# Will this change to a Trainium2 kernel pass its check?

The kernel runs 3 model parts in a row (bitnet, griffin, tinyllama) on the 8 cores of one Trainium2 chip. It is written with Tile and Bass and kept as a source tree under src/, which a build step joins into one file. The check builds it, runs it in the instruction-level simulator with the race detector on, and compares the outputs with a reference. The source before the change passes.

## The change

~~~diff
--- a/src/bitnet/attention.py
+++ b/src/bitnet/attention.py
@@ -45,8 +45,11 @@
         nmx, total, inv = (sm[:, j, 5 * self.c + self.i : 5 * self.c + self.i + 1] for j in range(3))
         nc.vector.reduce_max(nmx, s, axis=self.k.X, negate=True)
         nc.scalar.activation(self.p, s, ACT.Exp, bias=nmx, accum_out=total)
-        nc.vector.reciprocal(inv, total)
-        nc.gpsimd.tensor_scalar_mul(self.p, self.p, inv)
+        self.sums = total, inv
+    def normalize(self):
+        total, inv = self.sums
+        self.k.nc.vector.reciprocal(inv, total)
+        self.k.nc.gpsimd.tensor_scalar_mul(self.p, self.p, inv)
     def turn(self):
         nc, a = self.k.nc, self.k.arena
         ps = a.bank("tp", (OWN, 4, OWN), BF16)
@@ -75,6 +78,8 @@
         if step < len(tiles):
             tiles[step].scores()
             tiles[step].softmax()
+        if 0 <= step - 1 < len(tiles):
+            tiles[step - 1].normalize()
         if 0 <= step - LAG_TURN < len(tiles):
             tiles[step - LAG_TURN].turn()
         if 0 <= step - LAG_MIX:
@@ -82,7 +87,7 @@
             tiles[done].mix()
             if done % 5 == 4:
                 c = done // 5
-                landed.append(k.landing.data(c, 8 * MIX))
+                landed.append(k.landing.data(f"b_mix{c}", 8 * MIX))
                 by_core = landed[c].rearrange("p (r n) -> p r n", r=8)
                 k.exchange.gather((by_core, k.arena[f"b_mix{c}"][:], "R p n -> S p R n"))
     return landed
--- a/src/bitnet/mlp.py
+++ b/src/bitnet/mlp.py
@@ -1,6 +1,6 @@
 from src.bitnet.config import D, EPS, FFC, FFR, KC, MAIN, OWN, REM0, TC
 from src.common.layout import chunks, in_blocks, in_runs, own_columns
-from src.common.mm import ACT, chain, side_by_side
+from src.common.mm import ACT, chain
 from src.common.norms import rstd_from_sums
 from src.common.sums import added, partial
 def load(k):
@@ -11,10 +11,15 @@
         k.stream.load(a["b_wgu"][:, 16:, j, :], in_blocks(w[REM0:, :]), packet=2 * FFC)
 def load_down(k):
     a, w = k.arena, k.ins["bitnet_w_down"]
-    k.nc.gpsimd.memset(a["b_wdr"][:32, :], 0.0)
+    k.nc.gpsimd.memset(a["b_wdr"][:], 0.0)
     for m in range(3):
         k.stream.load(a["b_wd"][:, m, :], w[m * 128 : (m + 1) * 128, :])
     k.stream.load(a["b_wdr"][16:64, :], w[384:FFC, :])
+def pair_up(k):
+    for j in range(2):
+        k.nc.gpsimd.tensor_copy(k.arena["b_wgur"][:, :, j, :], k.arena["b_wgu"][:, :, j, FFC - 64 :])
+    for c in range(2):
+        k.nc.gpsimd.memset(k.arena[f"b_hidr{c}"][64:, :], 0.0)
 def scales(k, c, sums):
     nc, a = k.nc, k.arena
     ps = a.bank("misc", (128, 512))
@@ -34,7 +39,7 @@
     nc.vector.tensor_mul(r3, r3, rs)
 def gated(k, dst, c, turn, gate, up, n):
     nc, a = k.nc, k.arena
-    relu, act = (a["b_gated"][:n, turn % 3, j, :] for j in range(2))
+    relu, act = (a["b_gated"][:n, turn % 2, j, :] for j in range(2))
     nc.scalar.activation(relu, gate, ACT.Relu)
     nc.vector.tensor_mul(act, relu, up)
     nc.vector.tensor_mul(relu, relu, a[f"b_r3{c}"][:n, 1, :])
@@ -46,24 +51,22 @@
     def group(m):
         gate, up = (a.bank("acc", (128, TC)) for _ in range(2))
         for j, ps in enumerate((gate, up)):
-            chain(nc, ps[:], ((w[:, i, j, m * 128 : (m + 1) * 128], rhs[i]) for i in range(KC)))
+            last = chain(nc, ps[:], ((w[:, i, j, m * 128 : (m + 1) * 128], rhs[i]) for i in range(KC)))
         if m == 0:
             scales(k, c, sums)
+            k.stream.hold(last)
         gated(k, a[f"b_hid{c}"][:, m, :], c, m, gate[:], up[:], 128)
     def last():
         ps = a.bank("acc", (128, TC))
-        side_by_side(
-            nc,
-            [ps[64 * j : 64 * j + 64, :] for j in range(2)],
-            [[(w[:, i, j, FFC - 64 : FFC], rhs[i]) for j in range(2)] for i in range(KC)],
-        )
+        pairs = a["b_wgur"][:].rearrange("p i j n -> p i (j n)")
+        chain(nc, ps[:], ((pairs[:, i, :], rhs[i]) for i in range(KC)))
         up = a["b_gated"][64:128, 0, 1, :]
         nc.scalar.copy(up, ps[64:128, :])
         relu, act = a["b_gated"][:64, 0, 0, :], a["b_gated"][:64, 1, 0, :]
         nc.scalar.activation(relu, ps[:64, :], ACT.Relu)
         nc.vector.tensor_mul(act, relu, up)
         nc.vector.tensor_mul(relu, relu, a[f"b_r3{c}"][:64, 1, :])
-        nc.vector.tensor_mul(a[f"b_hidr{c}"][:], act, relu)
+        nc.vector.tensor_mul(a[f"b_hidr{c}"][:64], act, relu)
     return [lambda m=m: group(m) for m in range(3)] + [last]
 def down(k, c):
     a = k.arena
@@ -72,10 +75,10 @@
         return [(w[:, m, cols], hid[:, m, :]) for m in range(3)] + [(wr[:, cols], hidr[:])]
     main = lambda g: terms(slice(g // 2 * MAIN + g % 2, g // 2 * MAIN + MAIN, 2))
     rest = lambda g: terms(slice(REM0 + g * 128, REM0 + (g + 1) * 128))
-    part, partr = a[f"b_part{c}"], a[f"b_partr{c}"]
+    part, partr = a["b_part"], a["b_partr"]
     partial(k, part[:], 16, main)
     partial(k, partr[:], 4, rest)
-    landed = k.landing.data(c, 16 * TC + 8 * OWN)
+    landed = k.landing.data(f"b_sum{c}", 16 * TC + 8 * OWN)
     by_core = lambda ap: ap.rearrange("p (s n) -> p s n", s=8)
     k.exchange.scatter(
         (by_core(landed[:, : 16 * TC]), by_core(part[:]), "R p S n -> S p R n"),
@@ -84,8 +87,8 @@
     return landed
 def finish(k, c, landed):
     nc, a = k.nc, k.arena
-    ps = added(k, landed[:, : 16 * TC], 2)
-    nc.vector.tensor_add(a[f"b_y{c}"][:], ps[:].rearrange("p (m t) -> p m t", m=2), a[f"b_x1{c}"][:])
-    ps = added(k, landed[:, 16 * TC :], 1)
-    nc.vector.tensor_add(a[f"b_yr{c}"][:], ps[:], a[f"b_x1r{c}"][:])
+    rest = added(k, landed[:, 16 * TC :], 1)
+    main = added(k, landed[:, : 16 * TC], 2)
+    nc.vector.tensor_add(a[f"b_y{c}"][:], main[:].rearrange("p (m t) -> p m t", m=2), a[f"b_x1{c}"][:])
+    nc.vector.tensor_add(a[f"b_yr{c}"][:], rest[:], a[f"b_x1r{c}"][:])
 
--- a/src/bitnet/plan.py
+++ b/src/bitnet/plan.py
@@ -34,14 +34,17 @@
         Buf("b_xrr", (128, 2 * OWN), BF16, B_QKV, B_WO),
         Buf("b_wgu", (128, KC, 2, FFC), BF16, B_QKV, B_MLP),
         Buf("b_wd", (128, 3, D), BF16, B_QKV, B_MLP),
-        Buf("b_wdr", (64, D), BF16, B_QKV, B_MLP),
-        Buf("b_gated", (128, 3, 2, TC), F32, B_MLP, B_MLP),
+        Buf("b_wdr", (128, D), BF16, B_QKV, B_MLP),
+        Buf("b_wgur", (128, KC, 2, 64), BF16, B_ATT, B_MLP),
+        Buf("b_gated", (128, 2, 2, TC), F32, B_MLP, B_MLP),
+        Buf("b_part", (128, 8 * 2 * TC), BF16, B_MLP, G_IN),
+        Buf("b_partr", (128, 8 * OWN), BF16, B_MLP, G_IN),
     ]
     for c in "01":
         out += [
             Buf("b_mix" + c, (128, MIX), BF16, B_ATT, B_MLP),
-            Buf("b_x1" + c, (128, 2, TC), F32, B_WO, B_DOWN),
-            Buf("b_x1r" + c, (128, OWN), F32, B_WO, B_DOWN),
+            Buf("b_x1" + c, (128, 2, TC), F32, B_WO, G_IN),
+            Buf("b_x1r" + c, (128, OWN), F32, B_WO, G_IN),
             Buf("b_sq" + c, (128, 2, TC), BF16, B_WO, B_MLP),
             Buf("b_sqr" + c, (128, OWN), BF16, B_WO, B_MLP),
             Buf("b_xg" + c, (128, 2, TC), BF16, B_WO, B_DOWN),
@@ -49,9 +52,7 @@
             Buf("b_st" + c, (1, TC + OWN), F32, B_WO, B_DOWN),
             Buf("b_r3" + c, (128, 2, TC), F32, B_MLP, B_MLP),
             Buf("b_hid" + c, (128, 3, TC), BF16, B_MLP, B_MLP),
-            Buf("b_hidr" + c, (64, TC), BF16, B_MLP, B_MLP),
-            Buf("b_part" + c, (128, 8 * 2 * TC), BF16, B_MLP, G_IN),
-            Buf("b_partr" + c, (128, 8 * OWN), BF16, B_MLP, G_IN),
+            Buf("b_hidr" + c, (128, TC), BF16, B_ATT, B_MLP),
             Buf("b_y" + c, (128, 2, TC), BF16, B_MLP, G_MLP),
             Buf("b_yr" + c, (128, OWN), BF16, B_MLP, G_IN),
             Buf("b_ytok" + c, (OWN, 2, MAIN), BF16, B_DOWN, G_GATE),
--- a/src/bitnet/proj.py
+++ b/src/bitnet/proj.py
@@ -35,7 +35,7 @@
     nc.vector.tensor_scalar_mul(a[f"b_xgr{c}"][:], x1r[:], k.rows.col("b_gmr"))
 def hand_out(k, c):
     nc, a = k.nc, k.arena
-    landed = k.landing.data(c, 16 * TC + 8 * OWN)
+    landed = k.landing.data(f"b_x1{c}", 16 * TC + 8 * OWN)
     k.exchange.gather(
         share(landed[:, : 16 * TC], a[f"b_xg{c}"][:]),
         (landed[:, 16 * TC :].rearrange("p (r t) -> p r t", r=8), a[f"b_xgr{c}"][:], "R p t -> S p R t"),
--- a/src/common/arena.py
+++ b/src/common/arena.py
@@ -44,10 +44,14 @@
         self.bufs = {b.name: b for b in bufs}
         assert len(self.bufs) == len(bufs), "two buffers share a name"
         self.offsets = place(bufs)
-        self.tiles = {}
+        self.tiles, self.stage = {}, 0
+    def enter(self, stage):
+        assert stage > self.stage
+        self.stage = stage
     def __getitem__(self, name):
+        b = self.bufs[name]
+        assert b.first <= self.stage <= b.last, f"{name}: stages {b.first} to {b.last}, used in {self.stage}"
         if name not in self.tiles:
-            b = self.bufs[name]
             self.tiles[name] = self.sbuf.tile(list(b.shape), b.dtype, name=name, offset=self.offsets[name])
         return self.tiles[name]
     def bank(self, tag, shape, dtype=mybir.dt.float32):
--- a/src/common/landing.py
+++ b/src/common/landing.py
@@ -2,22 +2,23 @@
 from src.common.consts import ALWAYS
 from src.common.cores import BF16, F32
 SLOT = 3200
-SLOTS = 3
 STATS = 240
+SLOTS = {
+    "b_mix0": "a0", "b_x10": "a1", "b_sum0": "a2", "g_x0": "a0", "g_u0": "a1", "g_ts0": "a2", "g_x10": "a0", "g_sum0": "a1",
+    "b_mix1": "b0", "b_x11": "b1", "b_sum1": "b0", "g_x1": "b1", "g_u1": "b0", "g_ts1": "a1", "g_x11": "b0", "g_sum1": "b1",
+    "t_x": "b0", "t_mix": "b1", "t_y": "b0",
+}
 def buffers():
-    out = [Buf(f"l_data{c}{s}", (128, SLOT), BF16, *ALWAYS) for c in range(2) for s in range(SLOTS)]
+    out = [Buf("l_" + s, (128, SLOT), BF16, *ALWAYS) for s in sorted(set(SLOTS.values()))]
     return out + [Buf(f"l_stat{c}{s}", (8, STATS), F32, *ALWAYS) for c in range(2) for s in range(2)]
 class Landing:
     def __init__(self, k):
         self.k, self.turn = k, {}
     def aps(self):
         return [self.k.arena[b.name][:] for b in buffers()]
-    def data(self, c, width):
-        return self._next("data", c, SLOTS)[:, :width]
+    def data(self, name, width):
+        return self.k.arena["l_" + SLOTS[name]][:, :width]
     def stats(self, c, width):
-        return self._next("stat", c, 2)[:, :width]
-    def _next(self, kind, c, slots):
-        turn = self.turn.get((kind, c), -1) + 1
-        self.turn[kind, c] = turn
-        return self.k.arena[f"l_{kind}{c}{turn % slots}"]
+        turn = self.turn[c] = self.turn.get(c, -1) + 1
+        return self.k.arena[f"l_stat{c}{turn % 2}"][:, :width]
 
--- a/src/common/mm.py
+++ b/src/common/mm.py
@@ -4,7 +4,8 @@
 def chain(nc, out, terms):
     terms = list(terms)
     for i, (lhsT, rhs) in enumerate(terms):
-        nc.tensor.matmul(out, lhsT=lhsT, rhs=rhs, start=i == 0, stop=i == len(terms) - 1)
+        last = nc.tensor.matmul(out, lhsT=lhsT, rhs=rhs, start=i == 0, stop=i == len(terms) - 1)
+    return last
 def side_by_side(nc, outs, steps):
     steps = list(steps)
     for i, terms in enumerate(steps):
--- a/src/common/norms.py
+++ b/src/common/norms.py
@@ -1,9 +1,15 @@
-from src.common.mm import ACT, ALU, chain
+from src.common.arena import Buf
+from src.common.consts import ALWAYS
+from src.common.cores import F32
+from src.common.mm import ALU, chain
+from src.common.rsqrt import rsqrt
+def buffers():
+    return [Buf("n_mean", (128, 160), F32, *ALWAYS), Buf("n_step", (128, 160), F32, *ALWAYS)]
 def rstd_from_sums(k, out, sums, width, eps):
-    nc = k.nc
-    nc.vector.tensor_scalar(out, sums, 1.0 / width, eps, op0=ALU.mult, op1=ALU.add)
-    nc.scalar.activation(out, out, ACT.Sqrt)
-    nc.vector.reciprocal(out, out)
+    p, n = out.shape
+    mean, step = (k.arena[b][:p, :n] for b in ("n_mean", "n_step"))
+    k.nc.vector.tensor_scalar(mean, sums, 1.0 / width, eps, op0=ALU.mult, op1=ALU.add)
+    rsqrt(k, out, mean, step)
 def own_sums(k, row, squares):
     nc = k.nc
     ps, at = k.arena.bank("misc", (1, 512)), 0
--- /dev/null
+++ b/src/common/rsqrt.py
@@ -0,0 +1,14 @@
+from concourse import mybir
+from src.common.mm import ALU
+GUESS = 0x5F3759DF
+STEPS = 4
+def rsqrt(k, y, x, t):
+    nc = k.nc
+    bits = lambda ap: ap.bitcast(mybir.dt.int32)
+    nc.vector.tensor_scalar(bits(t), bits(x), 1, None, op0=ALU.logical_shift_right)
+    nc.vector.tensor_scalar(bits(y), bits(t), -1, GUESS, op0=ALU.mult, op1=ALU.add)
+    for _ in range(STEPS):
+        nc.vector.scalar_tensor_tensor(t, y, -0.5, y, op0=ALU.mult, op1=ALU.mult)
+        nc.vector.tensor_mul(t, t, x)
+        nc.vector.scalar_tensor_tensor(y, t, 1.5, y, op0=ALU.add, op1=ALU.mult)
+
--- a/src/common/stream.py
+++ b/src/common/stream.py
@@ -1,9 +1,17 @@
+from concourse import mybir
+SYNC = mybir.DependencyInfo(mybir.DependencyClass.Sync, mybir.DependencyReason.DATA)
 PACKET = 512
 class Stream:
     def __init__(self, k):
-        self.k = k
+        self.k, self.gate = k, None
+    def hold(self, until):
+        self.gate = until
     def load(self, dst, src, packet=PACKET):
-        return self.k.nc.sync.dma_start(out=dst, in_=src, max_dma_last_dim=packet)
+        load = self.k.nc.sync.dma_start(out=dst, in_=src, max_dma_last_dim=packet)
+        if self.gate is not None:
+            self.k.tc.add_manual_dep(load.ins, self.gate.ins.name, SYNC, reason="loads wait for an exchange")
+            self.gate = None
+        return load
     def small(self, dst, src):
         return self.k.nc.gpsimd.dma_start(out=dst, in_=src)
     def store(self, out, tile):
--- a/src/griffin/gates.py
+++ b/src/griffin/gates.py
@@ -25,22 +25,23 @@
             nc.scalar.activation(
                 a[f"g_{name}{c}"][:, m, :], ps[:], ACT.Tanh, bias=h[:, bias + m : bias + m + 1], scale=0.5
             )
-    for m in range(2):
-        recur(k, c, m)
-    ts = k.landing.data(c, 16 * n)
+    recur(k, c)
+    ts = k.landing.data(f"g_ts{c}", 16 * n)
     k.exchange.gather(share(ts, a[f"g_ts{c}"][:]))
     return ts
-def recur(k, c, m):
+def recur(k, c):
     nc, a = k.nc, k.arena
-    keep, feed, root, trail, u = (a[f"g_{x}{c}"][:, m, :] for x in ("tr", "ti", "root", "trail", "uc"))
-    s = a["g_half"][:, m : m + 1]
-    nc.scalar.activation(keep, keep, ACT.Exp, bias=s, scale=s)
-    nc.vector.scalar_tensor_tensor(root, keep, -1.0, keep, op0=ALU.mult, op1=ALU.mult)
-    nc.vector.tensor_scalar(root, root, 0.25, 0.25, op0=ALU.mult, op1=ALU.add)
-    nc.scalar.activation(root, root, ACT.Sqrt)
-    nc.vector.scalar_tensor_tensor(feed, feed, 1.0, u, op0=ALU.add, op1=ALU.mult)
-    nc.vector.tensor_mul(feed, feed, root)
-    first = 0.0 if c == 0 else a[f"g_trail{c - 1}"][:, m, -1:]
-    nc.vector.tensor_tensor_scan(trail, keep, feed, first, op0=ALU.mult, op1=ALU.add)
-    nc.vector.tensor_mul(a[f"g_ts{c}"][:, m, :], trail, a[f"g_side{c}"][:, m, :])
+    keep, feed, root, trail, u = (a[f"g_{x}{c}"] for x in ("tr", "ti", "root", "trail", "uc"))
+    for m in range(2):
+        s = a["g_half"][:, m : m + 1]
+        nc.scalar.activation(keep[:, m, :], keep[:, m, :], ACT.Exp, bias=s, scale=s)
+    nc.vector.scalar_tensor_tensor(root[:], keep[:], -1.0, keep[:], op0=ALU.mult, op1=ALU.mult)
+    nc.vector.tensor_scalar(root[:], root[:], 0.25, 0.25, op0=ALU.mult, op1=ALU.add)
+    nc.scalar.activation(root[:], root[:], ACT.Sqrt)
+    nc.vector.scalar_tensor_tensor(feed[:], feed[:], 1.0, u[:], op0=ALU.add, op1=ALU.mult)
+    nc.vector.tensor_mul(feed[:], feed[:], root[:])
+    for m in range(2):
+        first = 0.0 if c == 0 else a[f"g_trail{c - 1}"][:, m, -1:]
+        nc.vector.tensor_tensor_scan(trail[:, m, :], keep[:, m, :], feed[:, m, :], first, op0=ALU.mult, op1=ALU.add)
+    nc.vector.tensor_mul(a[f"g_ts{c}"][:], trail[:], a[f"g_side{c}"][:])
 
--- a/src/griffin/handover.py
+++ b/src/griffin/handover.py
@@ -7,7 +7,7 @@
     y, xg, sq, st = (a[f"{x}{c}"] for x in ("b_y", "g_xg", "g_sq", "g_st"))
     for m in range(2):
         nc.vector.tensor_scalar_mul(xg[:, m, :], y[:, m, :n], k.rows.col("g_g_a", m))
-    landed = k.landing.data(c, 16 * n)
+    landed = k.landing.data(f"g_x{c}", 16 * n)
     k.exchange.gather(share(landed, xg[:]))
     nc.scalar.activation(sq[:], y[:, :, :n], ACT.Square)
     own_sums(k, st[:], [[sq[:, m, :] for m in range(2)]])
--- a/src/griffin/inputs.py
+++ b/src/griffin/inputs.py
@@ -23,7 +23,7 @@
         u = a["g_u"][:, m, TAPS - 1 + t0 : TAPS - 1 + t0 + n]
         nc.scalar.activation(u, tmp, ACT.Identity, bias=k.rows.col("g_b_u", m))
         convolve(k, c, m)
-    u = k.landing.data(c, 16 * n)
+    u = k.landing.data(f"g_u{c}", 16 * n)
     k.exchange.gather(share(u, a[f"g_ub{c}"][:]))
     return u
 def convolve(k, c, m):
--- a/src/griffin/mlp.py
+++ b/src/griffin/mlp.py
@@ -13,7 +13,7 @@
     nc, a, n = k.nc, k.arena, CHUNKS[c][1]
     w, x, rs = a["g_wgu"], chunks(landed, n), a[f"g_rs2{c}"]
     def group(m):
-        gate, up = (a["g_gated"][:, m % 3, j, :n] for j in range(2))
+        gate, up = (a["g_gated"][:, m % 2, j, :n] for j in range(2))
         for j, dst in enumerate((gate, up)):
             ps = a.bank("acc", (128, n))
             chain(nc, ps[:], ((w[:, i, j, m * 128 : (m + 1) * 128], x[i]) for i in range(KC)))
@@ -30,7 +30,7 @@
         cols = slice(g // 2 * MAIN + g % 2, g // 2 * MAIN + MAIN, 2)
         return [(w[:, m, cols], hid[:, m, :]) for m in range(FFC // 128)]
     partial(k, part[:], 16, terms)
-    landed = k.landing.data(c, 16 * n)
+    landed = k.landing.data(f"g_sum{c}", 16 * n)
     by_core = lambda ap: ap.rearrange("p (s n) -> p s n", s=8)
     k.exchange.scatter((by_core(landed), by_core(part[:]), "R p S n -> S p R n"))
     return landed
--- a/src/griffin/plan.py
+++ b/src/griffin/plan.py
@@ -5,14 +5,16 @@
 VECTORS = ("g_a", "b_y", "b_u", "rate", "b_r", "b_i", "b_o", "g_m")
 def buffers():
     out = [
-        Buf("g_wyu", (128, KC, 2, MAIN), BF16, B_WO, G_GATE),
-        Buf("g_wri", (128, KC, 2, MAIN), BF16, B_WO, G_WO),
-        Buf("g_wo", (128, KC, MAIN), BF16, B_WO, G_MLP),
-        Buf("g_wgu", (128, KC, 2, FFC), BF16, B_DOWN, G_DOWN),
+        Buf("g_wyu", (128, KC, 2, MAIN), BF16, B_MLP, G_GATE),
+        Buf("g_wri", (128, KC, 2, MAIN), BF16, B_MLP, G_WO),
+        Buf("g_wo", (128, KC, MAIN), BF16, B_MLP, G_MLP),
+        Buf("g_wgu", (128, KC, 2, FFC), BF16, B_MLP, G_DOWN),
         Buf("g_wd", (128, FFC // 128, D), BF16, B_DOWN, G_DOWN),
         Buf("g_u", (128, 2, TAPS - 1 + TOKENS), F32, B_DOWN, G_GATE),
-        Buf("g_half", (128, 8), F32, B_DOWN, G_WO),
-        Buf("g_gated", (128, 3, 2, CHUNKS[0][1]), F32, G_MLP, G_DOWN),
+        Buf("g_half", (128, 8), F32, B_WO, G_WO),
+        Buf("g_gated", (128, 2, 2, CHUNKS[0][1]), F32, G_MLP, G_DOWN),
+        Buf("g_part0", (128, 8 * 2 * CHUNKS[0][1]), BF16, G_MLP, T_QKV),
+        Buf("g_part1", (128, 8 * 2 * CHUNKS[1][1]), BF16, G_MLP, T_QKV),
     ]
     for c, (_, n) in enumerate(CHUNKS):
         c = str(c)
@@ -35,7 +37,6 @@
             Buf("g_x1" + c, (128, 2, n), F32, G_WO, G_DOWN),
             Buf("g_x1g" + c, (128, 2, n), BF16, G_WO, G_DOWN),
             Buf("g_hid" + c, (128, FFC // 128, n), BF16, G_MLP, G_DOWN),
-            Buf("g_part" + c, (128, 8 * 2 * n), BF16, G_MLP, T_QKV),
             Buf("g_y" + c, (128, 2, n), BF16, G_DOWN, T_WO),
             Buf("g_ytok" + c, (80, 2, MAIN), BF16, G_DOWN, T_WO),
         ]
--- a/src/griffin/proj.py
+++ b/src/griffin/proj.py
@@ -14,7 +14,7 @@
             x1[:, m, :], ps[:], col("g_b_o", m), a[f"b_y{c}"][:, m, :n], op0=ALU.add, op1=ALU.add
         )
         nc.scalar.activation(x1g[:, m, :], x1[:, m, :], ACT.Copy, scale=col("g_g_m", m))
-    landed = k.landing.data(c, 16 * n)
+    landed = k.landing.data(f"g_x1{c}", 16 * n)
     k.exchange.gather(share(landed, x1g[:]))
     sq, st = a[f"g_sq{c}"], a[f"g_st2{c}"]
     nc.scalar.activation(sq[:], x1[:], ACT.Square)
--- a/src/schedule.py
+++ b/src/schedule.py
@@ -7,7 +7,7 @@
 from src.bitnet import proj as b_proj
 from src.bitnet import qkv as b_qkv
 from src.bitnet import rotary as b_rot
-from src.common import consts, landing
+from src.common import consts, landing, norms, stages
 from src.common.cores import Cores
 from src.common.exchange import Exchange
 from src.common.rows import Rows
@@ -28,7 +28,7 @@
 ENGINE = mybir.EngineType
 ORDERED = {ENGINE.PE, ENGINE.Activation, ENGINE.DVE, ENGINE.Pool, ENGINE.SP}
 def buffers(rows):
-    own = consts.buffers() + rows.buffers() + landing.buffers()
+    own = consts.buffers() + rows.buffers() + landing.buffers() + norms.buffers()
     return own + b_plan.buffers() + g_plan.buffers() + t_plan.buffers()
 def vectors():
     rows = Rows()
@@ -65,43 +65,52 @@
     b_qkv.trade(k, kv)
     b_rot.query_tables(k)
     b_qkv.q(k)
+    k.arena.enter(stages.B_ATT)
     mixes = b_att.attention(k)
+    k.arena.enter(stages.B_WO)
     k.rows.turn(k)
     b_inputs.residual(k)
     return mixes
 def bitnet_mlp(k, mixes):
-    for load in (g_in.load, g_gates.load, g_proj.load, t_cache.load_keys):
-        load(k)
+    b_mlp.pair_up(k)
+    g_gates.constants(k)
     x1, y, out = [], {}, {}
     for c in range(2):
         b_proj.project(k, c, mixes[c])
         x1.append(b_proj.hand_out(k, c))
+    k.arena.enter(stages.B_MLP)
     def down(c):
         y[c] = b_mlp.down(k, c)
     def finish(c):
         b_mlp.finish(k, c, y[c])
         out[c] = g_hand.hand_over(k, c)
-    weave(b_mlp.gate_up(k, 0, *x1[0]), (4, [lambda: down(0)]))
+    def load():
+        for part in (g_in.load, g_gates.load, g_proj.load, g_mlp.load):
+            part(k)
+    weave(b_mlp.gate_up(k, 0, *x1[0]), (1, [load]), (4, [lambda: down(0)]))
     weave(b_mlp.gate_up(k, 1, *x1[1]), (2, [lambda: finish(0)]), (4, [lambda: down(1)]))
+    k.arena.enter(stages.B_DOWN)
     b_out.output(k, 0)
-    g_mlp.load(k)
+    t_cache.load_keys(k)
     g_mlp.load_down(k)
-    g_gates.constants(k)
+    t_cache.load_values(k)
     t_rot.matrices(k)
     t_rot.mask(k)
     return out, lambda: finish(1)
 def griffin(k, x, finish_bitnet):
     u, ts, x1, y = {}, {}, {}, {}
+    k.arena.enter(stages.G_IN)
     u[0] = g_in.u_branch(k, 0, *x[0])
     g_in.side_branch(k, 0, x[0][0])
     finish_bitnet()
     t_cache.turn_keys(k, 0, 32)
     b_out.output(k, 1)
+    k.arena.enter(stages.G_GATE)
     ts[0] = g_gates.gates(k, 0, u[0])
     u[1] = g_in.u_branch(k, 1, *x[1])
     g_in.side_branch(k, 1, x[1][0])
     t_cache.turn_keys(k, 32, 60)
-    t_cache.load_rest(k)
+    k.arena.enter(stages.G_WO)
     t_cache.load_weights(k)
     k.outputs.store(0)
     x1[0] = g_proj.project(k, 0, ts[0])
@@ -112,8 +121,10 @@
         g_mlp.finish(k, c, y[c])
     def down(c):
         y[c] = g_mlp.down(k, c)
+    k.arena.enter(stages.G_MLP)
     weave(g_mlp.gate_up(k, 0, *x1[0]), (2, [project]))
     weave(g_mlp.gate_up(k, 1, *x1[1]), (4, [lambda: down(1), lambda: down(0)]))
+    k.arena.enter(stages.G_DOWN)
     finish(1)
     out = t_qkv.hand_over(k)
     finish(0)
@@ -121,10 +132,14 @@
         g_out.output(k, c)
     return out
 def tinyllama(k, x, sums):
+    k.arena.enter(stages.T_QKV)
     t_qkv.project(k, x, sums)
     t_qkv.turn(k)
+    k.arena.enter(stages.T_ATT)
     banks, new = t_att.scores(k)
     t_att.maxima(k, banks, new)
     t_att.weights(k, banks, new)
-    t_out.output(k, t_att.mix(k))
+    mixes = t_att.mix(k)
+    k.arena.enter(stages.T_WO)
+    t_out.output(k, mixes)
 
--- a/src/tinyllama/attention.py
+++ b/src/tinyllama/attention.py
@@ -99,7 +99,7 @@
     for g in range(2):
         src = lambda ap: ap.rearrange("p n (h g) -> p h n g", g=2)[:, :, :, g]
         nc.vector.tensor_mul(a["t_mix"][64 * g : 64 * g + 64], src(odd[:]), src(rec[:]))
-    landed = k.landing.data(1, 8 * COLS // 2)
+    landed = k.landing.data("t_mix", 8 * COLS // 2)
     k.exchange.gather((landed.rearrange("p (r n) -> p r n", r=8), a["t_mix"][:].rearrange("p h n -> p (h n)"), "R p n -> S p R n"))
     return landed
 
--- a/src/tinyllama/cache.py
+++ b/src/tinyllama/cache.py
@@ -9,10 +9,10 @@
     k.stream.load(a["t_wq"][:], in_runs(k.ins["tinyllama_w_q"], KC))
     for j, name in enumerate(("k", "v")):
         k.stream.load(a["t_wkv"][:, :, 64 * j : 64 * j + 64], in_runs(k.ins["tinyllama_w_" + name], KC))
-def load_rest(k):
+    k.stream.load(a["t_wo"][:], in_blocks(k.ins["tinyllama_w_o"]))
+def load_values(k):
     a = k.arena
     k.stream.load(a["t_vc"][:], k.ins["tinyllama_v_past"].rearrange("n o (p c) e -> p (n o) c e", c=BLOCKS), packet=640)
-    k.stream.load(a["t_wo"][:], in_blocks(k.ins["tinyllama_w_o"]))
 def turn_keys(k, lo, hi):
     nc, a = k.nc, k.arena
     keys = a["t_kc"][:].rearrange("p n c e -> p (n c e)")
--- a/src/tinyllama/output.py
+++ b/src/tinyllama/output.py
@@ -21,7 +21,7 @@
         nc.tensor.transpose(ps[:, m * 128 : (m + 1) * 128], y[:, m, :], a["c_ident"][:])
     for m in range(2):
         nc.scalar.copy(own_columns(tok[:], m), ps[:, m * 128 : (m + 1) * 128])
-    every = k.landing.data(1, 8 * MAIN)[:SEQS]
+    every = k.landing.data("t_y", 8 * MAIN)[:SEQS]
     k.exchange.gather((every.rearrange("p (r f) -> p r f", r=8), tok[:], "R p f -> S p R f"))
     k.stream.store(k.outs[2][:, :], every)
 
--- a/src/tinyllama/plan.py
+++ b/src/tinyllama/plan.py
@@ -1,13 +1,13 @@
 from src.common.arena import Buf
 from src.common.cores import BF16, F32
-from src.common.stages import B_DOWN, B_WO, G_DOWN, G_GATE, G_IN, G_WO, T_ATT, T_QKV, T_WO
+from src.common.stages import B_DOWN, G_DOWN, G_GATE, G_IN, G_WO, T_ATT, T_QKV, T_WO
 from src.tinyllama.config import BLOCKS, COLS, DH, GROUPS, KC, MAIN, OWN, SEQS
 def buffers():
     return [
         Buf("t_wq", (128, KC, GROUPS * DH), BF16, G_WO, T_QKV),
         Buf("t_wkv", (128, KC, 2 * DH), BF16, G_WO, T_QKV),
-        Buf("t_kc", (128, OWN, BLOCKS, DH), BF16, B_WO, G_GATE),
-        Buf("t_vc", (128, OWN, BLOCKS, DH), BF16, G_WO, T_ATT),
+        Buf("t_kc", (128, OWN, BLOCKS, DH), BF16, B_DOWN, G_GATE),
+        Buf("t_vc", (128, OWN, BLOCKS, DH), BF16, B_DOWN, T_ATT),
         Buf("t_kT", (128, OWN * BLOCKS // 2, 128), BF16, G_IN, T_ATT),
         Buf("t_wo", (128, KC, MAIN), BF16, G_WO, T_WO),
         Buf("t_rot", (128, 2, 128), BF16, B_DOWN, T_QKV),
--- a/src/tinyllama/qkv.py
+++ b/src/tinyllama/qkv.py
@@ -11,7 +11,7 @@
     y, sq = a["g_y1"][:, :, at : at + SEQS], a["t_sq"]
     for m in range(2):
         nc.vector.tensor_scalar_mul(a["t_xg"][:, m, :], y[:, m, :], k.rows.col("t_g_a", m))
-    landed = k.landing.data(1, 16 * SEQS)
+    landed = k.landing.data("t_x", 16 * SEQS)
     k.exchange.gather(share(landed, a["t_xg"][:]))
     nc.scalar.activation(sq[:], y, ACT.Square)
     own_sums(k, a["t_st"][:], [[sq[:, m, :] for m in range(2)]])
~~~

## Review

The diff replaces rotating landing slots with a fixed table, adds stage assertions in the arena, and merges b_part0 and b_part1 into one tile b_part. The first question is which lines of src/ call landing, exchange and bank, so that a hazard can be followed to its writer and reader.

~~~text
$ grep -rnE 'landing|exchange|\.bank\(|def added|def partial|added\(|partial\(' src
src/main.py:5:from src.common.landing import Landing
src/main.py:33:        k.rows.k, k.stream, k.landing, k.outputs = k, Stream(k), Landing(k), Outputs(k, 2)
src/griffin/gates.py:23:            ps = a.bank("acc", (128, n))
src/griffin/gates.py:30:    ts = k.landing.data(c, 16 * n)
src/griffin/gates.py:31:    k.exchange.gather(share(ts, a[f"g_ts{c}"][:]))
src/griffin/proj.py:11:        ps = a.bank("acc", (128, n))
src/griffin/proj.py:17:    landed = k.landing.data(c, 16 * n)
src/griffin/proj.py:18:    k.exchange.gather(share(landed, x1g[:]))
src/griffin/handover.py:10:    landed = k.landing.data(c, 16 * n)
src/griffin/handover.py:11:    k.exchange.gather(share(landed, xg[:]))
src/griffin/output.py:6:    k.exchange.to_first(*k.outputs.moves(1, tok, t0))
src/griffin/inputs.py:11:    ps = a.bank("acc", (128, n))
src/griffin/inputs.py:26:    u = k.landing.data(c, 16 * n)
src/griffin/inputs.py:27:    k.exchange.gather(share(u, a[f"g_ub{c}"][:]))
src/griffin/mlp.py:18:            ps = a.bank("acc", (128, n))
src/griffin/mlp.py:32:    partial(k, part[:], 16, terms)
src/griffin/mlp.py:33:    landed = k.landing.data(c, 16 * n)
src/griffin/mlp.py:35:    k.exchange.scatter((by_core(landed), by_core(part[:]), "R p S n -> S p R n"))
src/griffin/mlp.py:39:    ps = added(k, landed, 2)
src/schedule.py:10:from src.common import consts, landing
src/schedule.py:12:from src.common.exchange import Exchange
src/schedule.py:31:    own = consts.buffers() + rows.buffers() + landing.buffers()
src/schedule.py:47:        with Exchange(k, k.landing.aps() + b_plan.landings(k) + k.outputs.aps()) as k.exchange:
src/common/sums.py:4:def partial(k, dst, groups, terms):
src/common/sums.py:10:        ps = k.arena.bank("acc", (128, per * n))
src/common/sums.py:18:def added(k, landed, groups):
src/common/sums.py:22:    ps = k.arena.bank("acc", (128, width))
src/common/outputs.py:13:        ps = a.bank("tp", (tile, tiles, 256), BF16)
src/common/rows.py:39:        ps = a.bank("tp", (128, 2, 32), BF16)
src/common/exchange.py:10:    def __init__(self, k, landings):
src/common/exchange.py:11:        self.k, self.landings, self.pending = k, landings, []
src/common/exchange.py:13:        self.scope = self.k.tc.collective(replica_groups=GROUP, shared_outs=self.landings, sems=2 * SETS)
src/common/norms.py:9:    ps, at = k.arena.bank("misc", (1, 512)), 0
src/common/norms.py:16:    rows = k.landing.stats(c, row.shape[-1])
src/common/norms.py:17:    k.exchange.gather((rows, row, "R p n -> S (R p) n"))
src/common/norms.py:20:    ps = k.arena.bank("misc", (128, 512))
src/tinyllama/output.py:12:        ps = a.bank("acc", (128, SEQS))
src/tinyllama/output.py:19:    ps = a.bank("tp", (SEQS, MAIN), BF16)
src/tinyllama/output.py:24:    every = k.landing.data(1, 8 * MAIN)[:SEQS]
src/tinyllama/output.py:25:    k.exchange.gather((every.rearrange("p (r f) -> p r f", r=8), tok[:], "R p f -> S p R f"))
(86 lines in all)
~~~

The list places the exchange in src/common/exchange.py, where line 13 passes self.landings as shared_outs with sems=2 * SETS; it did not show the stage names, and the output is cut at 40 of 86 lines. From that line: how are the semaphores of an exchange picked, and who increments and waits?

~~~text
$ cat -n src/common/exchange.py | sed -n '1,75p'
1	from concourse import mybir
2	from concourse.libnrt import ArmIdentity, get_dma_mask_from_physical
3	from src.common.cores import CORES, GROUP
4	POOL = [mybir.EngineType.Pool]
5	SETS = 40
6	UNSETTLED = 3
7	ENGINES = 8
8	PHYSICAL = {(arm.node_id_4, arm.logical): int(arm) % 128 for arm in (ArmIdentity(i, n=512) for i in range(512))}
9	class Exchange:
10	    def __init__(self, k, landings):
11	        self.k, self.landings, self.pending = k, landings, []
12	    def __enter__(self):
13	        self.scope = self.k.tc.collective(replica_groups=GROUP, shared_outs=self.landings, sems=2 * SETS)
14	        self.cc = self.scope.__enter__()
15	        self.free = list(zip(self.cc.sems[::2], self.cc.sems[1::2]))
16	        return self
17	    def __exit__(self, *error):
18	        if error[0] is None:
19	            self._settle(0)
20	        return self.scope.__exit__(*error)
21	    def _settle(self, keep):
22	        while len(self.pending) > keep:
23	            sem, count, sources = self.pending.pop(0)
24	            self.cc.wait_inc(sem, count, acquire_for_writing=sources, block_collective=True)
25	    def _sent(self, read, count, sources):
26	        self.pending.append((read, count, sources))
27	        self._settle(UNSETTLED)
28	    def gather(self, *moves):
29	        self._broadcast(moves, "repeat")
30	    def scatter(self, *moves):
31	        self._broadcast(moves, "rearrange")
32	    def _broadcast(self, moves, kind):
33	        (sem, read), total, sources = self.free.pop(0), 0, []
34	        for dst, src, pattern, *plain in moves:
35	            total += self.cc.remote_dma_broadcast_einops(dst, src, remote_sem=sem, local_sem=read, **{kind: pattern})
36	            sources += plain or [src]
37	        self.cc.wait_inc(sem, total, acquire=[m[0] for m in moves])
38	        self._sent(read, self.k.nc.gpsimd.remote_dma_broadcast_local_sem_inc * len(moves), sources)
39	    def to_sibling(self, *moves):
40	        sem, read = self.free.pop(0)
41	        for arm in self.k.tc.SwitchCoreId(POOL, n=128):
42	            self._send(arm, arm.pa.phys ^ 1, sem, read, moves)
43	        self._sent(read, ENGINES * len(moves), [m[1] for m in moves])
44	        self.cc.wait_inc(sem, ENGINES * len(moves), acquire=[m[0] for m in moves])
45	    def to_first(self, *moves):
46	        sem, read = self.free.pop(0)
47	        for arm in self.k.tc.SwitchCoreId(POOL, n=512):
48	            rank = arm.logical % CORES
49	            first = PHYSICAL[arm.node_id_4, arm.logical - rank]
50	            self._send(arm, first, sem, read, [(dst(rank), src) for dst, src in moves])
51	            if rank == 0:
52	                total = ENGINES * len(moves) * CORES
53	                self.cc.wait_inc(sem, total, acquire=[dst(r) for dst, _ in moves for r in range(CORES)])
54	        self._sent(read, ENGINES * len(moves), [m[1] for m in moves])
55	    def _send(self, arm, target, sem, read, moves):
56	        for dst, src in moves:
57	            self.cc.remote_dma(
58	                dst,
59	                src,
60	                remote_sem=sem,
61	                local_sem=read,
62	                pid=target % CORES,
63	                routing_id=arm.pa.rid,
64	                dma_engine_mask=engines(arm.pa.phys, target),
65	            )
66	def engines(src, dst):
67	    mask = get_dma_mask_from_physical(src, dst)
68	    while mask.bit_count() > ENGINES:
69	        mask &= mask - 1
70	    return mask
~~~

Exchange gives each call its own semaphore pair, announces a broadcast's arrivals at line 37 with a wait_inc that acquires the destinations, and delays the source wait until UNSETTLED = 3 later sends are pending (lines 21-27). Hazards: b_part rewritten before its scatter is settled; landing slots rewritten by a remote core; stage assertions; placement; hold; bank order in finish. Where does the library define wait_inc and its acquire_for_writing rule?

~~~text
$ grep -rnE 'acquire_for_writing|def collective|block_collective|shared_outs' lib/concourse
(library or docs, not printed)
~~~

The grep pointed to lib/concourse/tile.py lines 607 to 734 for the collective scope and its wait_inc. From exchange.py line 24: which program order does the library demand between a send, its source wait and a later writer of the source?

~~~text
$ cat -n lib/concourse/tile.py | sed -n '598,677p'
(library or docs, not printed)
~~~

The norms grep hits at lines 16 and 17 show a stats gather; how many sends stand in norms.py, and what surrounds them?

~~~text
$ cat -n src/common/norms.py | sed -n '1,30p'
1	from src.common.mm import ACT, ALU, chain
2	def rstd_from_sums(k, out, sums, width, eps):
3	    nc = k.nc
4	    nc.vector.tensor_scalar(out, sums, 1.0 / width, eps, op0=ALU.mult, op1=ALU.add)
5	    nc.scalar.activation(out, out, ACT.Sqrt)
6	    nc.vector.reciprocal(out, out)
7	def own_sums(k, row, squares):
8	    nc = k.nc
9	    ps, at = k.arena.bank("misc", (1, 512)), 0
10	    for group in squares:
11	        m = group[0].shape[-1]
12	        chain(nc, ps[:, at : at + m], [(k.arena["c_ones"][:, 0:1], sq) for sq in group])
13	        at += m
14	    nc.vector.tensor_copy(row, ps[:, :at])
15	def share_sums(k, c, row):
16	    rows = k.landing.stats(c, row.shape[-1])
17	    k.exchange.gather((rows, row, "R p n -> S (R p) n"))
18	    return rows
19	def rstd_of_rows(k, out, rows, width, eps):
20	    ps = k.arena.bank("misc", (128, 512))
21	    n = rows.shape[-1]
22	    k.nc.tensor.matmul(ps[:, :n], lhsT=k.arena["c_ones8"][:], rhs=rows, start=True, stop=True)
23	    rstd_from_sums(k, out, ps[:, :n], width, eps)
~~~

The tile.py lines showed that Tile by itself gives a later writer of the source of a send with local_sem no wait for its completion; the kernel has to announce that with wait_inc on the slot, naming the source in acquire_for_writing. norms.py showed one send in share_sums at line 17 and none in own_sums. From the b_part hunk: which sends does griffin/handover.py trace inside finish(0)?

~~~text
$ cat -n src/griffin/handover.py | sed -n '1,30p'
1	from src.common.layout import share
2	from src.common.mm import ACT
3	from src.common.norms import own_sums, share_sums
4	from src.griffin.config import CHUNKS
5	def hand_over(k, c):
6	    nc, a, n = k.nc, k.arena, CHUNKS[c][1]
7	    y, xg, sq, st = (a[f"{x}{c}"] for x in ("b_y", "g_xg", "g_sq", "g_st"))
8	    for m in range(2):
9	        nc.vector.tensor_scalar_mul(xg[:, m, :], y[:, m, :n], k.rows.col("g_g_a", m))
10	    landed = k.landing.data(c, 16 * n)
11	    k.exchange.gather(share(landed, xg[:]))
12	    nc.scalar.activation(sq[:], y[:, :, :n], ACT.Square)
13	    own_sums(k, st[:], [[sq[:, m, :] for m in range(2)]])
14	    return landed, share_sums(k, c, st[:])
~~~

handover.py shows two sends: the gather at line 11 and share_sums at line 14. If these are the sends between scatter(0) and the second partial, pending holds three and scatter(0) is unsettled. Next in src/schedule.py, from the weave hunk: in which order does weave trace down(0), finish(0) and down(1), and which queues must keep their order?

~~~text
$ cat -n src/schedule.py | sed -n '28,107p'
28	ENGINE = mybir.EngineType
29	ORDERED = {ENGINE.PE, ENGINE.Activation, ENGINE.DVE, ENGINE.Pool, ENGINE.SP}
30	def buffers(rows):
31	    own = consts.buffers() + rows.buffers() + landing.buffers()
32	    return own + b_plan.buffers() + g_plan.buffers() + t_plan.buffers()
33	def vectors():
34	    rows = Rows()
35	    for add in (b_plan.rows, g_plan.rows, t_plan.rows):
36	        add(rows)
37	    return rows
38	def run(k):
39	    with k.tc.manual_schedule(engines=ORDERED):
40	        k.rows.load_rows(k, first=True)
41	        b_inputs.load(k)
42	        b_inputs.load_tables(k)
43	        k.cores = Cores(k.nc)
44	        b_qkv.load(k)
45	        b_proj.load(k)
46	        consts.make(k)
47	        with Exchange(k, k.landing.aps() + b_plan.landings(k) + k.outputs.aps()) as k.exchange:
48	            mixes = bitnet_attention(k)
49	            griffin_in = bitnet_mlp(k, mixes)
50	            tinyllama_in = griffin(k, *griffin_in)
51	            tinyllama(k, *tinyllama_in)
52	        k.outputs.store(1)
53	def bitnet_attention(k):
54	    b_inputs.squares(k)
55	    k.rows.turn(k, first=True)
56	    b_inputs.turn(k)
57	    b_att.masks(k)
58	    k.rows.load_rows(k)
59	    b_inputs.load_residual(k)
60	    kv = b_qkv.kv(k)
61	    b_inputs.scale(k)
62	    b_rot.tables(k)
63	    b_mlp.load(k)
64	    b_mlp.load_down(k)
65	    b_qkv.trade(k, kv)
66	    b_rot.query_tables(k)
67	    b_qkv.q(k)
68	    mixes = b_att.attention(k)
69	    k.rows.turn(k)
70	    b_inputs.residual(k)
71	    return mixes
72	def bitnet_mlp(k, mixes):
73	    for load in (g_in.load, g_gates.load, g_proj.load, t_cache.load_keys):
74	        load(k)
75	    x1, y, out = [], {}, {}
76	    for c in range(2):
77	        b_proj.project(k, c, mixes[c])
78	        x1.append(b_proj.hand_out(k, c))
79	    def down(c):
80	        y[c] = b_mlp.down(k, c)
81	    def finish(c):
82	        b_mlp.finish(k, c, y[c])
83	        out[c] = g_hand.hand_over(k, c)
84	    weave(b_mlp.gate_up(k, 0, *x1[0]), (4, [lambda: down(0)]))
85	    weave(b_mlp.gate_up(k, 1, *x1[1]), (2, [lambda: finish(0)]), (4, [lambda: down(1)]))
86	    b_out.output(k, 0)
87	    g_mlp.load(k)
88	    g_mlp.load_down(k)
89	    g_gates.constants(k)
90	    t_rot.matrices(k)
91	    t_rot.mask(k)
92	    return out, lambda: finish(1)
93	def griffin(k, x, finish_bitnet):
94	    u, ts, x1, y = {}, {}, {}, {}
95	    u[0] = g_in.u_branch(k, 0, *x[0])
96	    g_in.side_branch(k, 0, x[0][0])
97	    finish_bitnet()
98	    t_cache.turn_keys(k, 0, 32)
99	    b_out.output(k, 1)
100	    ts[0] = g_gates.gates(k, 0, u[0])
101	    u[1] = g_in.u_branch(k, 1, *x[1])
102	    g_in.side_branch(k, 1, x[1][0])
103	    t_cache.turn_keys(k, 32, 60)
104	    t_cache.load_rest(k)
105	    t_cache.load_weights(k)
106	    k.outputs.store(0)
107	    x1[0] = g_proj.project(k, 0, ts[0])
~~~

schedule.py shows engines kept in order by manual_schedule at line 39, down(0) traced at line 84, and line 85 naming finish(0) ahead of down(1) by weave positions 2 and 4. From mlp.down in the diff: what writes b_part in partial, and which engine reads the landing first in added?

~~~text
$ cat -n src/common/sums.py | sed -n '1,32p'
1	from concourse import mybir
2	from src.common.mm import evacuate
3	BANK = 512
4	def partial(k, dst, groups, terms):
5	    nc = k.nc
6	    n = dst.shape[-1] // groups
7	    per = BANK // n
8	    for g0 in range(0, groups, per):
9	        count = min(per, groups - g0)
10	        ps = k.arena.bank("acc", (128, per * n))
11	        for g in range(count):
12	            pairs = terms(g0 + g)
13	            for i, (lhsT, rhs) in enumerate(pairs):
14	                nc.tensor.matmul(
15	                    ps[:, g * n : (g + 1) * n], lhsT=lhsT, rhs=rhs, start=i == 0, stop=i == len(pairs) - 1
16	                )
17	        evacuate(k, dst[:, g0 * n : (g0 + count) * n], ps[:, : count * n])
18	def added(k, landed, groups):
19	    nc = k.nc
20	    width = landed.shape[-1] // 8
21	    n = width // groups
22	    ps = k.arena.bank("acc", (128, width))
23	    for g in range(groups):
24	        for r in range(8):
25	            at = r * width + g * n
26	            nc.tensor.matmul(
27	                ps[:, g * n : (g + 1) * n],
28	                lhsT=k.arena["c_ident"][:],
29	                rhs=landed[:, at : at + n],
30	                start=r == 0,
31	                stop=r == 7,
32	            )
~~~

sums.py shows PE reading the arrived landing at lines 26 to 32 and evacuate writing b_part at line 17, its engine not shown. So PE waits for arrivals in finish(0), before the second partial. Where does the simulator keep the sender's source read for the race detector?

~~~text
$ grep -rnE '(source|src|local_sem|broadcast|remote|descriptor|dma).*(race|happens|vector.?clock|clock|ordered)|(race|happens.before|vector.?clock).*(source|src|local_sem|broadcast|remote|descriptor|dma)' lib/concourse/bass_interp.py
(library or docs, not printed)
~~~

The grep showed that bass_interp.py line 1554 keeps a _RdmaRdState for race detection, and did not show what orders the source read. From that name: where does bass_interp.py name _RdmaRdState and local_sem?

~~~text
$ grep -rnE '_RdmaRdState|\.rd\b|rd_state|rdma_rd|local_sem' lib/concourse/bass_interp.py
(library or docs, not printed)
~~~

bass_interp.py imports _RdmaRdState at line 78 and has a comment ending at line 1549 that names a local_sem at its group's full count as what retires something; what that is was not shown. Around that comment: which record is retired by the local semaphore?

~~~text
$ cat -n lib/concourse/bass_interp.py | sed -n '1532,1611p'
(library or docs, not printed)
~~~

The comments on the message fields at lines 1542 to 1549 name a READ direction, for the sender's read of the receiving core's memory, and say that an access without a semaphore on the receiving core to announce it is retired once the local semaphore of the sender has counted the whole group; a local send's rule was not shown. The first list was cut, so this one asks for each send or settling in src/, and for where evacuate and weave are defined.

~~~text
$ grep -rnE 'exchange\.[a-z_]+\(|share_sums\(|_settle\(|def (evacuate|weave)|turn ==|engine|nc\.(vector|scalar|gpsimd)\.(tensor_)?copy\(out|enumerate\(.*steps|extras|^    [A-Z]_?[A-Z]+ =|range\(1[0-9]\)' src
src/griffin/gates.py:31:    k.exchange.gather(share(ts, a[f"g_ts{c}"][:]))
src/griffin/proj.py:18:    k.exchange.gather(share(landed, x1g[:]))
src/griffin/proj.py:22:    return landed, share_sums(k, c, st[:])
src/griffin/handover.py:11:    k.exchange.gather(share(landed, xg[:]))
src/griffin/handover.py:14:    return landed, share_sums(k, c, st[:])
src/griffin/output.py:6:    k.exchange.to_first(*k.outputs.moves(1, tok, t0))
src/griffin/inputs.py:27:    k.exchange.gather(share(u, a[f"g_ub{c}"][:]))
src/griffin/mlp.py:35:    k.exchange.scatter((by_core(landed), by_core(part[:]), "R p S n -> S p R n"))
src/schedule.py:39:    with k.tc.manual_schedule(engines=ORDERED):
src/common/mm.py:10:    for i, terms in enumerate(steps):
src/common/mm.py:13:def evacuate(k, dst, ps):
src/common/stages.py:1:B_QKV, B_ATT, B_WO, B_MLP, B_DOWN, G_IN, G_GATE, G_WO, G_MLP, G_DOWN, T_QKV, T_ATT, T_WO = range(13)
src/common/weave.py:1:def weave(steps, *others):
src/common/weave.py:5:    for i, step in enumerate(steps):
src/common/layout.py:11:    return [landed[:, i * n : (i + 1) * n] for i in range(16)]
src/common/exchange.py:19:            self._settle(0)
src/common/exchange.py:21:    def _settle(self, keep):
src/common/exchange.py:27:        self._settle(UNSETTLED)
src/common/exchange.py:64:                dma_engine_mask=engines(arm.pa.phys, target),
src/common/exchange.py:66:def engines(src, dst):
src/common/norms.py:15:def share_sums(k, c, row):
src/common/norms.py:17:    k.exchange.gather((rows, row, "R p n -> S (R p) n"))
src/tinyllama/output.py:25:    k.exchange.gather((every.rearrange("p (r f) -> p r f", r=8), tok[:], "R p f -> S p R f"))
src/tinyllama/attention.py:103:    k.exchange.gather((landed.rearrange("p (r n) -> p r n", r=8), a["t_mix"][:].rearrange("p h n -> p (h n)"), "R p n -> S p R n"))
src/tinyllama/qkv.py:15:    k.exchange.gather(share(landed, a["t_xg"][:]))
src/tinyllama/qkv.py:18:    return landed, share_sums(k, 1, a["t_st"][:])
src/bitnet/proj.py:39:    k.exchange.gather(
src/bitnet/proj.py:47:    return landed, share_sums(k, c, st[:])
src/bitnet/output.py:14:    k.exchange.to_first(*k.outputs.moves(0, tok, t0), (rest, rtok[:, 0, :]))
src/bitnet/mlp.py:80:    k.exchange.scatter(
src/bitnet/attention.py:87:                k.exchange.gather((by_core, k.arena[f"b_mix{c}"][:], "R p n -> S p R n"))
src/bitnet/qkv.py:33:    k.exchange.to_sibling((a["b_kT"][:, 1, :], a["b_kT"][:, 0, :]), (a["b_v"][:, 1, :], a["b_v"][:, 0, :]))
~~~

The list shows that gate_up itself has no send, so two stand between scatter(0) and the second partial, handover.py lines 11 and 14. The bodies of evacuate and weave, lines of mm.py and weave.py, were not shown. The remaining question is whether the check reports the unordered write of b_part.

## Verdict

1. The change replaces the per-chunk b_part0/b_part1 and b_partr0/b_partr1 by shared b_part and b_partr. Before, separate tiles, both live from B_MLP to G_IN, kept chunk 1's partials off chunk 0's send source.
2. Now down(1) writes, through evacuate at sums.py line 17, what scatter(0) sends. A broadcast uses local_sem (exchange.py line 35), and tile.py says a dependent then inherits nothing about completion. The source wait is made by _settle.
3. _sent settles until 3 are pending. scatter(0) gives one; finish(0) adds the gather at handover.py line 11 and share_sums at line 14. That is 1 + 2 = 3, so scatter(0) stays unsettled. Its wait comes after scatter(1) is appended, after the writes of the second partial.
4. PE does read arrivals in finish(0) (sums.py lines 26-32), but those say that peers' data reached this core, not that this core's sends were read out. The simulator's treatment of a local send's source read was not shown, so the detector's report is likely, not proved.
5. Still open: the landing table's reuse by remote cores, arena placement, the gate of stream.hold, banks in finish, the stages of tiles not shown, and rsqrt's integer arithmetic. stages.py line 1 starts at B_QKV = 0, matching the initial stage.
6. The shared source weighs most and likely comes out as a write racing with the DMA read.

Forecast: data race.

## The check

~~~text
tile_stack_bitnet_griffin_tinyllama.py: 41 modules, 1631 lines
E   concourse.bass_interp.WorkerRaceCondition: Worker process crashed during simulation: 1 (exit code 1), 2 (exit code 1), 4 (exit code 1), 5 (exit code 1), 6 (exit code 1), 7 (exit code 1), 8 (exit code 1)
E   Worker 1 raised bass_rust.RaceCondition: Single-core race (core 0)
E   WRITE(b_part_1335) without proper synchronization with prior op READ(b_part_1335) that updates collective_15_88 to 16, but this WRITE only waited on collective_15_88 >= 0. The prior op reads the source of core 0's remote-DMA group 11: 4 of 8 directions arrived; core 0 semaphore 115: arrival value 2, this WRITE is ordered after 32; core 5 semaphore 115: arrival value 12, this WRITE is ordered after 0; core 7 semaphore 115: arrival value 12, this WRITE is ordered after 0; core 1 semaphore 115: arrival value 16, this WRITE is ordered after 0 (semaphore values counted in increments since the start of the program).
E   Prior Instruction I-1433 :  PL RemoteDMABroadcastHostgenTriggerAnt wait:S[Activation_88]>=47 out=[dt.bfloat16@l_a2_153_set:[[3200, 128], [1, 2560]]] in=[dt.bfloat16@b_part_1335_set:[[2560, 128], [1, 2560]]] contiguous_bytes=640 remote_sem=115 remote_sem_name=collective_14_88 local_sem_update=SyncUpdate(sync_type='semaphore', id=116, ant_name='collective_15_88', update_mode='sem-add-imm', update_value=16, update_reg=None) src_stride_d=640 src_stride_i=262144 src_stride_j=0 dst_stride_s=640 dst_stride_i=262144 dst_stride_j=0 dim_i=128 dim_j=1 dst_shared=False cce=0 cce_dtype=0 replica_group_size=8 port_peer_only=False  layer=timed_kernel
E   Current Instruction I-1683 : DVE TensorCopy wait:S[PE_88]>=790 out=[dt.bfloat16@b_part_1335_set:[[2560, 128], [1, 480]]] in=[dt.float32@ps_acc_1670_set:[[480, 128], [1, 480]]]  update:S[DVE_88]++1 layer=timed_kernel
E   Prior READ AP: PhysicalAccessPattern(ap=[[2560, 128], [1, 320]], offset=0, dtype=dt.bfloat16, dynamic_ap_info=None, memref='b_part_1335', memsetref='b_part_1335_set', shape_register=None, bass_ap=None)
E   Current WRITE AP: PhysicalAccessPattern(ap=[[2560, 128], [1, 480]], offset=0, dtype=dt.bfloat16, dynamic_ap_info=None, memref='b_part_1335', memsetref='b_part_1335_set', shape_register=None, bass_ap=None)
E   Shadow view of prior READ:261
E   Shadow view of current WRITE:1036
E   Prior Instruction Traceback:
E     File "test_sim_stack_bitnet_griffin_tinyllama.py", line 1161, in test_tile_stack_bitnet_griffin_tinyllama
E       _rtest()
E     File "test_sim_stack_bitnet_griffin_tinyllama.py", line 867, in test_tile_stack_bitnet_griffin_tinyllama
E       _ret = tile_stack_bitnet_griffin_tinyllama_kernel(tc, ins, outs)
E     File "src/main.py:34, in tile_stack_bitnet_griffin_tinyllama_kernel
E       schedule__run(k)
E     File "src/schedule.py:49, in schedule__run
E       griffin_in = schedule__bitnet_mlp(k, mixes)
E     File "src/schedule.py:90, in schedule__bitnet_mlp
E       common_weave__weave(bitnet_mlp__gate_up(k, 0, *x1[0]), (1, [load]), (4, [lambda: down(0)]))
E     File "src/common/weave.py:11, in common_weave__weave
E       one()
E     File "src/schedule.py:90, in <lambda>
E       common_weave__weave(bitnet_mlp__gate_up(k, 0, *x1[0]), (1, [load]), (4, [lambda: down(0)]))
E     File "src/schedule.py:83, in down
E       y[c] = bitnet_mlp__down(k, c)
E     File "src/bitnet/mlp.py:83, in bitnet_mlp__down
E       k.exchange.scatter(
E     File "src/common/exchange.py:31, in scatter
E       self._broadcast(moves, "rearrange")
E     File "src/common/exchange.py:35, in _broadcast
E       total += self.cc.remote_dma_broadcast_einops(dst, src, remote_sem=sem, local_sem=read, **{kind: pattern})
E     File "concourse/tile.py", line 989, in remote_dma_broadcast_einops
E     File "concourse/bass.py", line 830, in remote_dma_broadcast_einops
E   Current Instruction Traceback:
E     File "test_sim_stack_bitnet_griffin_tinyllama.py", line 1161, in test_tile_stack_bitnet_griffin_tinyllama
E       _rtest()
E     File "test_sim_stack_bitnet_griffin_tinyllama.py", line 867, in test_tile_stack_bitnet_griffin_tinyllama
...
E     File "src/common/mm.py:19, in common_mm__evacuate
E       k.nc.vector.tensor_copy(dst, ps)
E   caused by RuntimeError: in instruction I-1683: OpDebugInfo(OpDebugInfoData { op_name: None, tensorizer_id: None, filename: Some("tile_stack_bitnet_griffin_tinyllama.py"), lineno: Some(425), bass_funcname: Some("common_mm__evacuate"), kernel_name: Some("test_tile_stack_bitnet_griffin_tinyllama:timed_kernel"), 
E   (The other workers' errors are in this exception's `raised`, and on stderr.)
1 failed
~~~

## Finding the cause

The output names a DVE write of b_part in evacuate that waited on collective_15 for 0 while the broadcast of b_part in scatter(0) adds 16, which confirms point 3 of the verdict. Where in down of the changed src/bitnet/mlp.py can a settling stand so that it precedes the writes of both b_part and b_partr?

~~~text
$ cat -n src/bitnet/mlp.py | sed -n '40,94p'
40	def gated(k, dst, c, turn, gate, up, n):
41	    nc, a = k.nc, k.arena
42	    relu, act = (a["b_gated"][:n, turn % 2, j, :] for j in range(2))
43	    nc.scalar.activation(relu, gate, ACT.Relu)
44	    nc.vector.tensor_mul(act, relu, up)
45	    nc.vector.tensor_mul(relu, relu, a[f"b_r3{c}"][:n, 1, :])
46	    nc.vector.tensor_mul(dst, act, relu)
47	def gate_up(k, c, landed, sums):
48	    nc, a, w = k.nc, k.arena, k.arena["b_wgu"]
49	    rest = landed[:, 16 * TC :].rearrange("p (j t) -> p j t", j=4)
50	    rhs = chunks(landed, TC) + [rest[:, j, :] for j in range(4)]
51	    def group(m):
52	        gate, up = (a.bank("acc", (128, TC)) for _ in range(2))
53	        for j, ps in enumerate((gate, up)):
54	            last = chain(nc, ps[:], ((w[:, i, j, m * 128 : (m + 1) * 128], rhs[i]) for i in range(KC)))
55	        if m == 0:
56	            scales(k, c, sums)
57	            k.stream.hold(last)
58	        gated(k, a[f"b_hid{c}"][:, m, :], c, m, gate[:], up[:], 128)
59	    def last():
60	        ps = a.bank("acc", (128, TC))
61	        pairs = a["b_wgur"][:].rearrange("p i j n -> p i (j n)")
62	        chain(nc, ps[:], ((pairs[:, i, :], rhs[i]) for i in range(KC)))
63	        up = a["b_gated"][64:128, 0, 1, :]
64	        nc.scalar.copy(up, ps[64:128, :])
65	        relu, act = a["b_gated"][:64, 0, 0, :], a["b_gated"][:64, 1, 0, :]
66	        nc.scalar.activation(relu, ps[:64, :], ACT.Relu)
67	        nc.vector.tensor_mul(act, relu, up)
68	        nc.vector.tensor_mul(relu, relu, a[f"b_r3{c}"][:64, 1, :])
69	        nc.vector.tensor_mul(a[f"b_hidr{c}"][:64], act, relu)
70	    return [lambda m=m: group(m) for m in range(3)] + [last]
71	def down(k, c):
72	    a = k.arena
73	    hid, hidr, w, wr = a[f"b_hid{c}"], a[f"b_hidr{c}"], a["b_wd"], a["b_wdr"]
74	    def terms(cols):
75	        return [(w[:, m, cols], hid[:, m, :]) for m in range(3)] + [(wr[:, cols], hidr[:])]
76	    main = lambda g: terms(slice(g // 2 * MAIN + g % 2, g // 2 * MAIN + MAIN, 2))
77	    rest = lambda g: terms(slice(REM0 + g * 128, REM0 + (g + 1) * 128))
78	    part, partr = a["b_part"], a["b_partr"]
79	    partial(k, part[:], 16, main)
80	    partial(k, partr[:], 4, rest)
81	    landed = k.landing.data(f"b_sum{c}", 16 * TC + 8 * OWN)
82	    by_core = lambda ap: ap.rearrange("p (s n) -> p s n", s=8)
83	    k.exchange.scatter(
84	        (by_core(landed[:, : 16 * TC]), by_core(part[:]), "R p S n -> S p R n"),
85	        (by_core(landed[:, 16 * TC :]), by_core(partr[:]), "R p S n -> S p R n"),
86	    )
87	    return landed
88	def finish(k, c, landed):
89	    nc, a = k.nc, k.arena
90	    rest = added(k, landed[:, 16 * TC :], 1)
91	    main = added(k, landed[:, : 16 * TC], 2)
92	    nc.vector.tensor_add(a[f"b_y{c}"][:], main[:].rearrange("p (m t) -> p m t", m=2), a[f"b_x1{c}"][:])
93	    nc.vector.tensor_add(a[f"b_yr{c}"][:], rest[:], a[f"b_x1r{c}"][:])
~~~

tile.py line 733 carries the wait_inc parameters; does a wait with block_collective placed before the writers order a DVE writer of the sources after it?

~~~text
$ cat -n lib/concourse/tile.py | sed -n '725,804p'
(library or docs, not printed)
~~~

The writes of b_part and b_partr stand at mlp.py lines 79 and 80, and tile.py states that this core's later writes of the buffers that a wait_inc names in acquire_for_writing wait for the announced count. Does settling all but the latest two sends ahead of those writes remove the race?

The check names a DVE copy in common_mm__evacuate (mm.py line 19) writing b_part without an order after the read of it by core 0's broadcast from scatter in bitnet/mlp.py line 83. That broadcast, one of the scatter's two, adds 16 to collective_15, and the write waited for 0. exchange.py line 27 leaves up to UNSETTLED = 3 source waits outstanding. Down(0) leaves its scatter pending; finish(0) then adds two gathers, at handover.py line 11 and norms.py's share_sums. Three are pending, so the scatter's wait comes only when down(1) has traced its own scatter, after its partials. The change set this off by giving both chunks the single b_part and b_partr of plan.py; separate tiles per chunk needed no such wait. Settling down to two pending sends at the start of down puts the wait before the writers.

~~~diff
--- a/src/bitnet/mlp.py
+++ b/src/bitnet/mlp.py
@@ -76,6 +76,7 @@
     main = lambda g: terms(slice(g // 2 * MAIN + g % 2, g // 2 * MAIN + MAIN, 2))
     rest = lambda g: terms(slice(REM0 + g * 128, REM0 + (g + 1) * 128))
     part, partr = a["b_part"], a["b_partr"]
+    k.exchange._settle(2)
     partial(k, part[:], 16, main)
     partial(k, partr[:], 4, rest)
     landed = k.landing.data(f"b_sum{c}", 16 * TC + 8 * OWN)
~~~

The write of b_part in down(1) should then be ordered after collective_15 reaches 32, 16 for each of the scatter's two broadcasts, so the reported race should go away. The kernel likely passes. The remaining risk is another hazard of the change that this race masked, most likely a remote core's write into a landing slot of the new table.

~~~text
tile_stack_bitnet_griffin_tinyllama.py: 41 modules, 1632 lines
Relative error of output 0 in the simulator: 5.390e-03
Relative error of output 1 in the simulator: 6.940e-03
Relative error of output 2 in the simulator: 7.001e-03
1 passed
~~~

## Why

In src/bitnet/plan.py the change replaces b_part0 and b_part1 by one b_part for both chunks. down(0) scatters it, and finish(0) adds two gathers (handover.py line 11, share_sums in norms.py). With UNSETTLED = 3 in exchange.py, the scatter's source wait is still pending when down(1) writes new partials into b_part. The check raised RaceCondition: a DVE TensorCopy into b_part waited on collective_15 for 0, while the broadcast that reads b_part updates it to 16. With one added line, k.exchange._settle(2) before the partials, the check passed.

In these runs, writing the second partials into the tile of a scatter whose source wait was still pending raced, while writing them after that wait, or into a tile of their own as in the source before the change, held.

Read before the verdict: src/common/exchange.py:1-75, lib/concourse/tile.py:598-677, src/common/norms.py:1-30, src/griffin/handover.py:1-30, src/schedule.py:28-107, src/common/sums.py:1-32, lib/concourse/bass_interp.py:1532-1611.
